# Will this change to a Trainium2 kernel pass its check?

The kernel runs 3 model parts in a row (llama1b, internvit, internlm) on the 8 cores of one Trainium2 chip. It is written with Tile and Bass and kept as a source tree under src/, which a build step joins into one file. The check builds it, runs it in the instruction-level simulator with the race detector on, and compares the outputs with a reference. The source before the change passes.

## The change

~~~diff
--- a/src/common/consts.py
+++ b/src/common/consts.py
@@ -18,9 +18,8 @@
     pool.mark(nc.gpsimd.memset(a.pick[:], 0.0))
     pool.settle()
     for place, value in ((a.kT[64:128], 0.0), (a.kT[64:65], 1.0), (a.qT[64:128], 0.0)):
-        e.at["pads"] = pool.mark(nc.gpsimd.memset(place, value))
+        e.at["pads"] = e.at["fills"] = pool.mark(nc.gpsimd.memset(place, value))
         pool.settle()
-    e.at["fills"] = pool.mark(nc.gpsimd.memset(a.own[:], 0.0))
 def bias_rows(e):
     nc, a, pool = e.nc, e.arena, e.pool
     e.at["half"] = pool.mark(nc.gpsimd.memset(a.half[:], -0.5))
--- a/src/common/env.py
+++ b/src/common/env.py
@@ -2,7 +2,7 @@
 from src.common.banks import Banks
 from src.common.exchange import Exchange
 from src.common.lanes import Gate, Lane
-from src.common.places import SLOTS
+from src.common.places import NOW
 from src.common.stream import Stream
 class Env:
     def __init__(self, tc, ins, outs):
@@ -14,7 +14,7 @@
         self.gates, self.at = [], {}
         self.arena = Arena(nc)
         self.banks = Banks(nc)
-        self.stream = Stream(self, self.arena.slots, SLOTS)
+        self.stream = Stream(self, self.arena.slots, NOW)
         self.exchange = Exchange(self)
     def gate(self, name, tensors):
         g = Gate(self.tc, name, tensors)
--- a/src/common/places.py
+++ b/src/common/places.py
@@ -1,9 +1,11 @@
 from math import prod
 from src.common.names import BF, F32
 SLOT, SLOTS = 8192, 12
+NOW = 10
 TOP = SLOT * SLOTS
 LATE = (TOP + 96448, TOP + 104640, TOP + 22048)
 PLAN = {
+    "hX": (SLOT * NOW, [128, 8, 768], BF),
     "ident": (TOP, [128, 128], BF),
     "mask": (TOP + 256, [128, 128], BF),
     "pick": (TOP + 512, [128, 208], BF),
@@ -34,6 +36,8 @@
     "hTA": (TOP + 22048, [128, 8, 768], BF),
     "silu": (TOP + 34336, [128, 2, 384], F32),
     "pT": (TOP + 37408, [128, 2, 6, 4, 128], BF),
+    "xnX": (TOP + 49696, [128, 2048], BF),
+    "hsX": (TOP + 53792, [128, 16, 3, 16], BF),
     "part": (TOP + 49696, [128, 3, 2048], BF),
     "recvA": (TOP + 61984, [128, 3, 2048], BF),
     "recvB": (TOP + 74272, [128, 3, 2048], BF),
--- a/src/common/stream.py
+++ b/src/common/stream.py
@@ -1,4 +1,4 @@
-SHARING = 29
+SHARING = 26
 class Stream:
     def __init__(self, e, tensors, now):
         self.e, self.tensors, self.gates = e, tensors, {}
--- a/src/common/vectors.py
+++ b/src/common/vectors.py
@@ -22,10 +22,10 @@
         e.at[name] = gate.raise_by(16)
 def load_biases(e):
     rows = e.arena.vecrows
-    e.act.wait(e.at["fills"])
+    e.sp.wait(e.at["fills"])
     gate = e.gate("biases", [rows])
     for name, (at, n) in BIASES.items():
-        e.nc.scalar.dma_start(out=rows[at : at + n, :], in_=e.ins[name][:].rearrange("(k p) -> k p", p=128)).then_inc(gate.sem, 16)
+        e.nc.sync.dma_start(out=rows[at : at + n, :], in_=e.ins[name][:].rearrange("(k p) -> k p", p=128)).then_inc(gate.sem, 16)
         e.at["bias_rows"] = gate.raise_by(16)
 def turn_biases(e):
     a, b = e.arena, e.banks.next(e.pe)
--- a/src/llama/attention.py
+++ b/src/llama/attention.py
@@ -17,7 +17,7 @@
 def output(e, t):
     a = e.arena
     part = a.part[:, t % 3, :]
-    mix.output(e, C, t, view(e.stream.tensor("w_o"), [2, 2048]), part, [e.stream.mark["w_o"]], [e.at.get((f"o{t - 3}", "sent"))])
+    mix.output(e, C, t, view(e.stream.tensor("w_o"), [2, 2048]), part, [e.stream.mark["w_o"]], [e.at[f"o{t - 3}" if t > 2 else "hX", "sent"]])
     if t == C.tiles - 1:
         e.stream.release("w_o", e.at["1part", t, "pe"])
     if t != 3:
--- a/src/llama/config.py
+++ b/src/llama/config.py
@@ -1,4 +1,5 @@
 from src.common.config import Attention
 TILES, WIDTH = 6, 2048
+ROWS = (slice(0, 48), slice(64, 112))
 ATTENTION = Attention("1", 4, TILES, True, "adaa", q="qT", k="kT", v="v", p="pT", mix="mix", mixT="mixT", small="small", reads=1024, inv=16)
 
--- a/src/llama/front.py
+++ b/src/llama/front.py
@@ -3,7 +3,9 @@
 from src.common.names import AF
 from src.common.norm import inv_sqrt
 from src.common.turn import scaled, turn
+from src.llama import own
 from src.llama.config import TILES, WIDTH
+DIRECT = 3
 def factors(e, t):
     nc, a, act = e.nc, e.arena, e.act
     x, ss = e.stream.tensor(("x", t))[:, 0:WIDTH], a.small[:, t : t + 1]
@@ -30,25 +32,32 @@
 def project(e, t):
     queries(e, t)
     keys_values(e, t)
+def tokens(e, t, k):
+    if t < DIRECT:
+        return e.arena.xT[:, t % 2, k, :], e.at["xT", t, k // 8]
+    return own.turned(e, t, k), e.at["hX", "got"]
 def queries(e, t):
-    a, pe = e.arena, e.pe
+    pe = e.pe
     b, wq = e.banks.next(pe), view(e.stream.tensor("w_q"), [16, 256])
     for k in range(16):
-        pe.wait(e.at["xT", t, k // 8], e.stream.mark["w_q", k // 8])
-        e.nc.tensor.matmul(out=b.f[:, 0:256], lhsT=a.xT[:, t % 2, k, :], rhs=wq[:, k, :], start=k == 0, stop=k == 15)
+        x, ready = tokens(e, t, k)
+        pe.wait(ready, e.stream.mark["w_q", k // 8])
+        e.nc.tensor.matmul(out=b.f[:, 0:256], lhsT=x, rhs=wq[:, k, :], start=k == 0, stop=k == 15)
     e.at["q", t] = b
 def keys_values(e, t):
     nc, a, pe, act = e.nc, e.arena, e.pe, e.act
     b, wkv = e.at["q", t], view(e.stream.tensor("w_kv"), [2, 16, 64])
     pe.wait(e.stream.mark["w_kv"])
     for k in range(16):
-        ins = nc.tensor.matmul(out=b.f[:, 256:384], lhsT=a.xT[:, t % 2, k, :], rhs=wkv[:, :, k, :], start=k == 0, stop=k == 15)
+        ins = nc.tensor.matmul(out=b.f[:, 256:384], lhsT=tokens(e, t, k)[0], rhs=wkv[:, :, k, :], start=k == 0, stop=k == 15)
     e.at["qkv", t] = pe.mark(ins)
     if t == TILES - 1:
         e.stream.release("w_q", e.at["qkv", t])
         e.stream.release("w_kv", e.at["qkv", t])
-    act.wait(e.at["qkv", t], e.at["rs", t], e.at.get(("turned", t - 2)))
-    rs = a.small[:, 8 + t : 9 + t]
+        for slot in (10, 11):
+            e.stream.join(slot, e.at["qkv", t])
+    act.wait(e.at["qkv", t], e.at.get(("rs", t)), e.at.get(("turned", t - 2)))
+    rs = a.small[:, 8 + t : 9 + t] if t < DIRECT else 1.0
     e.at["qk", t] = act.mark(nc.scalar.activation(out=a.qk[:, t % 2], in_=b.f[:, 0:320], func=AF.Copy, scale=rs))
     b.free = e.at["v", t] = act.mark(nc.scalar.activation(out=a.v[:, t, 0, 0:64], in_=b.f[:, 320:384], func=AF.Copy, scale=rs))
 
--- a/src/llama/middle.py
+++ b/src/llama/middle.py
@@ -1,27 +1,18 @@
-from concourse import bass
 from src.common import rows, vectors
 from src.common.names import AF, AXIS, OP
 from src.common.norm import inv_sqrt, over_rms
 from src.common.turn import columns, scaled
-from src.llama.config import TILES, WIDTH
-ROWS = (slice(0, 48), slice(64, 112))
-def own(e, pid):
-    nc, a = e.nc, e.arena
-    gate = e.gate("own", [a.own])
+from src.llama.config import ROWS, WIDTH
+def clear(e):
     e.pool.wait(e.at["pick"], e.at["fills"])
     e.pool.settle()
-    e.at["x1_zero"] = e.pool.mark(nc.gpsimd.memset(a.x1[32:64, :], 0.0))
+    e.at["x1_zero"] = e.pool.mark(e.nc.gpsimd.memset(e.arena.x1[32:64, :], 0.0))
     e.pool.settle()
-    e.sp.wait(e.at["fills"])
-    for t in range(TILES):
-        r = rows.first_row(t)
-        nc.sync.dma_start(out=a.own[r : r + 16, :], in_=e.ins["llama1b_x"][bass.ds(pid * 16 + 128 * t, 16), :]).then_inc(gate.sem, 16)
-        e.at["own"] = gate.raise_by(16)
 def residual(e, half):
     nc, a, act, dve = e.nc, e.arena, e.act, e.dve
     rw, recv = ROWS[half], a.recvB if half else a.recvA
     e.pe.wait(e.at["pick"])
-    dve.wait(e.at["own"], e.at["pick"], e.at["x1_zero"])
+    dve.wait(e.at["own", half], e.at["pick"], e.at["x1_zero"])
     sq = a.small[rw, 40:44]
     cols = [slice(512 * q, 512 * q + 512) for q in range(4)]
     for q0 in (0, 2):
--- /dev/null
+++ b/src/llama/own.py
@@ -0,0 +1,34 @@
+from concourse import bass
+from src.common import vectors
+from src.common.names import AF, OP
+from src.common.norm import inv_sqrt, over_rms
+from src.common.rows import first_row
+from src.common.turn import columns
+from src.llama.config import ROWS, WIDTH
+def load(e, lane, pid, half):
+    a = e.arena
+    gate = e.gate(f"own{half}", [a.own])
+    for t in range(3 * half, 3 * half + 3):
+        r = first_row(t)
+        lane.eng.dma_start(out=a.own[r : r + 16, :], in_=e.ins["llama1b_x"][bass.ds(pid * 16 + 128 * t, 16), :]).then_inc(gate.sem, 16)
+        e.at["own", half] = gate.raise_by(16)
+def norm(e, _=0):
+    nc, a, act, rw = e.nc, e.arena, e.act, ROWS[1]
+    ss, rs = a.small[rw, 46:47], a.small[rw, 47:48]
+    act.wait(e.at["own", 1])
+    squared = act.mark(nc.scalar.activation(out=a.xnX[rw, :], in_=a.own[rw, :], func=AF.Square, accum_out=ss))
+    e.at["normedX"] = over_rms(e, a.own, a.xnX, rs, rw, 0, inv_sqrt(e, rs, ss, 1.0 / WIDTH, squared, rw))
+def spread(e, _=0):
+    nc, a, dve, g = e.nc, e.arena, e.dve, vectors.gain(e, "llama1b_g_a")
+    dve.wait(e.at["llama1b_g_a"])
+    def evacuate(b, k0, turned):
+        dve.wait(turned)
+        src = b.b[:].rearrange("p (k n) -> p k n", k=8)[:, :, 0:48].rearrange("p k (s i) -> p k s i", i=16)
+        gain = g[:, k0 : k0 + 8].unsqueeze(2).unsqueeze(3).broadcast_to([128, 8, 3, 16])
+        out = a.hsX[:, :, :, k0 : k0 + 8].rearrange("p i s k -> p k s i")
+        return dve.mark(nc.vector.tensor_tensor(out=out, in0=src, in1=gain, op=OP.mult))
+    last = columns(e, a.xnX, ROWS[1], 16, e.at["normedX"], evacuate)
+    e.exchange.send("hX", a.hX[:], a.hsX[:].rearrange("p i s k -> p (i s k)"), [a.hX, a.hsX], [last], repeat="R p f -> S p R f")
+def turned(e, t, k):
+    return e.arena.hX[:].rearrange("p r (i m) -> p (r i) m", i=16)[:, :, 16 * (t - 3) + k]
+
--- a/src/llama/plan.py
+++ b/src/llama/plan.py
@@ -1,4 +1,5 @@
 from src.common.stream import blocks, features, view
+FIRST = 5
 def loads(ins):
     w = lambda name: ins["llama1b_w_" + name]
     x = lambda t: (("x", t), lambda s: [(s[:, 0:2048], ins["llama1b_x"][128 * t : 128 * t + 128, :])])
@@ -7,7 +8,7 @@
         ("w_q", lambda s: [(view(s, [16, 256])[:, 8 * i : 8 * i + 8], features(w("q")[:, :], 16)[:, 8 * i : 8 * i + 8]) for i in range(2)]),
         x(1),
         ("w_kv", lambda s: [(view(s, [16, 64], 1024 * i), features(w(c)[:, :], 16)) for i, c in enumerate("kv")]),
-        *(x(t) for t in range(2, 6)),
+        x(2),
         ("w_o", lambda s: [(view(s, [2, 2048]), blocks(w("o")[:, :]))]),
     ]
     for j in range(0, 8, 2):
--- a/src/llama/rotary.py
+++ b/src/llama/rotary.py
@@ -1,10 +1,12 @@
 from src.common.names import OP
 from src.common.turn import turn
-def load(e, t):
-    gate = e.gate(f"trig{t}", [e.arena.trig])
+def load(e, lo, hi):
+    gate = e.gate(f"trig{lo}", [e.arena.trig])
     for i, name in enumerate(("cos", "sin")):
-        e.nc.scalar.dma_start(out=e.arena.trig[:, i, t], in_=e.ins["llama1b_" + name][128 * t : 128 * t + 128, :]).then_inc(gate.sem, 16)
-        e.at["trig", t] = gate.raise_by(16)
+        src = e.ins["llama1b_" + name][128 * lo : 128 * hi, :].rearrange("(t p) n -> p t n", p=128)
+        e.nc.sync.dma_start(out=e.arena.trig[:, i, lo:hi], in_=src).then_inc(gate.sem, 16)
+        done = gate.raise_by(16)
+    e.at.update({("trig", t): done for t in range(lo, hi)})
 def products(e, t):
     nc, a, dve, pool = e.nc, e.arena, e.dve, e.pool
     qk, ra, rb = a.qk[:, t % 2], a.rot_a, a.rot_b
--- a/src/llama/tail.py
+++ b/src/llama/tail.py
@@ -2,7 +2,7 @@
 from src.common.stream import view
 from src.common.matmul import share
 from src.common.names import OP
-from src.llama.middle import ROWS
+from src.llama.config import ROWS
 PIECE_PLACE = (("partL", 0), ("partL", 1), ("partR", 0), ("partR", 1), ("partL", 2), ("partL", 0), ("partL", 1))
 PIECE_SEND = ("r0", "r0", "r2", "r2", "r4", "r5", "r5")
 LEFT_SENDS = ((0, 2), (2, 4), (4, 5))
--- a/src/orders.py
+++ b/src/orders.py
@@ -1,6 +1,6 @@
 ATTENTION1 = """
-    f0 F0 q0 f1 F1 k0 R0 Q1 h0 H0 R1 F2 f2 F3 f3 S0 h1 Q2 D0 H1 F4 f4 M0 R2 Q3 h2 H2 S1 S2 D1 T0 M1 Q4 R3 D2 h3 H3 V0 M2 T1 X0 S3 D3 V1
-    T2 R4 W0 X1 V2 W1 X2 F5 f5 W2 h4 q5 H4 M3 k5 S4 R5 D4 T3 h5 V3 H5 M4 X3 A0 E0 w3 W3 B0 T4 S5 D5 V4 M5 X4 T5 W4 V5 X5 W5"""
+    F0 N0 q0 P0 f0 F1 k0 f1 R0 Q1 h0 H0 R1 F2 f2 S0 h1 Q2 D0 H1 M0 R2 S1 D1 T0 Q3 h2 H2 S2 M1 Q4 R3 D2 h3 H3 V0 M2 T1 X0 S3 D3 V1
+    T2 R4 W0 X1 V2 W1 X2 W2 h4 q5 H4 M3 k5 S4 R5 D4 T3 h5 V3 H5 M4 X3 A0 E0 w3 W3 B0 T4 S5 D5 V4 M5 X4 T5 W4 V5 X5 W5"""
 HIDDEN = "G0 G1 G2 A1 E1 G3 g4 B1 u4 G5 G6 G7 I0 I1 I2 I3 I4 I5 I6 I7"
 HAND_OVER = "L1 L2 L3 L4 L5 a0 n0 R0 p0 r2 a1 n1 r3 r4 p1 b0"
 LAYER2 = "r5 Q0 R3 Q1 v0 S0 D0 S1 S2"
--- a/src/schedule.py
+++ b/src/schedule.py
@@ -6,19 +6,17 @@
 from src.common.sections import section
 from src.internlm import plan as lm_plan
 from src.internvit import plan as iv_plan
-from src.llama import plan, rotary
-FIRST_LOADS = 13
+from src.llama import own, plan, rotary
 def start(e):
     loads = [*plan.loads(e.ins), *iv_plan.loads(e.ins), *lm_plan.loads(e.ins)]
-    e.stream.want(*loads[:FIRST_LOADS])
+    e.stream.want(*loads[: plan.FIRST])
+    rotary.load(e, 0, 3)
     vectors.load_gains(e, ["llama1b_g_a"], e.nc.scalar)
+    own.load(e, e.act, e.nc.scalar.partition_id(), 1)
     warm.start(e, 12)
-    rotary.load(e, 0)
     e.nc.scalar.preload_act_table_set(steps.EXP)
-    rotary.load(e, 1)
     consts.fill(e)
-    rotary.load(e, 2)
-    return loads[FIRST_LOADS:]
+    return loads[plan.FIRST :]
 def in_flight(*parts):
     return [way + part for way in ("got_", "sent_") for part in parts]
 def run(tc, ins, outs):
@@ -27,14 +25,14 @@
     e.y = rank0.buffers(nc, BF)
     queues = {mybir.EngineType.SP, mybir.EngineType.Activation}
     with tc.manual_schedule(engines=queues):
-        with section(e, "main", ["load32", "load33", "load34"]):
+        with section(e, "main", ["load29", "load30", "load31"]):
             held = start(e)
             pid = nc.sync.partition_id()
             steps.run_early(e, orders.ATTENTION1 + " " + orders.HIDDEN, pid, held)
             steps.run_late(e, orders.HAND_OVER)
             steps.run_late(e, orders.LAYER2)
         rank0.store(e, nc.sync, pid, "y0", (1, 6))
-        with section(e, "layer2", ["load36", *in_flight("y1a", "y1b")]):
+        with section(e, "layer2", ["load33", *in_flight("y1a", "y1b")]):
             steps.run_late(e, orders.LAYER2B)
         rank0.store(e, nc.sync, pid, "y0", (0, 6), rank0.RIGHT)
         rank0.store(e, nc.sync, pid, "y0", (0, 1))
--- a/src/steps.py
+++ b/src/steps.py
@@ -11,9 +11,9 @@
 from src.internvit import project as iv_project
 from src.internvit import tail as iv_tail
 from src.internvit import up as iv_up
-from src.llama import attention, front, hidden, middle, rotary, tail
+from src.llama import attention, front, hidden, middle, own, rotary, tail
 EARLY = {
-    "F": front.columns, "f": front.factors, "Q": front.project, "q": front.queries, "k": front.keys_values, "R": rotary.products,
+    "N": own.norm, "P": own.spread, "F": front.columns, "f": front.factors, "Q": front.project, "q": front.queries, "k": front.keys_values, "R": rotary.products,
     "h": rotary.sums, "H": rotary.heads, "S": attention.scores, "D": attention.maxima,
     "M": attention.max_rows, "T": attention.weights, "V": attention.values, "X": attention.columns, "W": attention.output,
     "A": middle.residual, "E": middle.scale, "B": middle.spread, "G": lambda e, j: hidden.run(e, 0, j), "I": lambda e, j: hidden.run(e, 1, j),
@@ -27,26 +27,31 @@
     "b": rank0.part, "w": warm.keep, "y": lm_front.norm, "z": lm_front.spread, "K": lm_up.run, "J": lm_down.run, "O": lm_tail.run,
 }
 EXP, GELU, SILU = "natural_log_exp_and_others", "gelu_apprx_tanh_and_others", "silu_and_others"
+def more(e, held, n, mark):
+    e.sp.wait(mark)
+    e.stream.want(*held[:n])
+    del held[:n]
 def after_early(e, step, pid, held):
-    if step == "F0":
-        for t in (3, 4, 5):
-            rotary.load(e, t)
-    elif step == "k0":
+    if step == "k0":
         consts.picker(e)
-    elif step == "F3":
+    elif step == "F2":
+        rotary.load(e, 3, 6)
         vectors.load_biases(e)
         vectors.load_gains(e, [n for n in vectors.GAINS if n != "llama1b_g_a"], e.nc.sync)
+        more(e, held, 3, e.at["hX", "got"])
     elif step == "Q2":
         consts.bias_rows(e)
     elif step == "W0":
-        middle.own(e, pid)
+        middle.clear(e)
+        own.load(e, e.sp, pid, 0)
         vectors.turn_biases(e)
-    if step == "B0":
+    elif step == "A0":
+        more(e, held, 2, e.at["o2", "got"])
+    elif step == "B0":
         attention.send(e, 3)
-    if step in ("B0", "B1"):
-        now = held[:4] if step == "B0" else held[4:]
-        e.sp.wait(e.at["h" + step[1], "got"])
-        e.stream.want(*now)
+        more(e, held, 4, e.at["h0", "got"])
+    elif step == "B1":
+        more(e, held, len(held), e.at["h1", "got"])
     elif step == "W5":
         through = [lane.last() for lane in (e.pe, e.act, e.dve, e.pool)]
         e.stream.join(12, *through)
~~~

## Review

The diff puts hX into the PLAN of src/common/places.py, and xnX and hsX beside part. Which byte ranges do these tiles share with other tiles, and which tiles are declared there?

~~~text
$ cat -n src/common/places.py | sed -n '1,80p'
1	from math import prod
2	from src.common.names import BF, F32
3	SLOT, SLOTS = 8192, 12
4	TOP = SLOT * SLOTS
5	LATE = (TOP + 96448, TOP + 104640, TOP + 22048)
6	PLAN = {
7	    "ident": (TOP, [128, 128], BF),
8	    "mask": (TOP + 256, [128, 128], BF),
9	    "pick": (TOP + 512, [128, 208], BF),
10	    "cols": (TOP + 928, [128, 8], F32),
11	    "gains": (TOP + 960, [128, 80], BF),
12	    "z": (TOP + 1312, [128, 2, 4, 65], BF),
13	    "small": (TOP + 2368, [128, 48], F32),
14	    "eps": (TOP + 2560, [128, 1], F32),
15	    "small2": (TOP + 112832, [128, 64], F32),
16	    "biased": (TOP + 113088, [128, 128], BF),
17	    "bias49": (TOP + 113344, [128, 32], BF),
18	    "half": (TOP + 113408, [128, 1], F32),
19	    "x1": (TOP + 2592, [128, 2048], F32),
20	    "own": (TOP + 10784, [128, 2048], BF),
21	    "y0": (TOP + 10784, [128, 2048], BF),
22	    "xn": (TOP + 14880, [128, 2048], BF),
23	    "junk": (TOP + 14880, [128, 2048], BF),
24	    "xn2": (TOP + 14880, [128, 1024], BF),
25	    "brow": (TOP + 16928, [33, 1024], BF),
26	    "hs": (TOP + 18976, [128, 2, 16, 48], BF),
27	    "vecrows": (TOP + 18976, [128, 128], BF),
28	    "hs2a": (TOP + 18976, [128, 8, 32], BF),
29	    "hs2b": (TOP + 19488, [128, 8, 48], BF),
30	    "hs3a": (TOP + 20256, [128, 8, 16], BF),
31	    "hs3b": (TOP + 20512, [128, 8, 64], BF),
32	    "hs4": (TOP + 21536, [128, 16, 16], BF),
33	    "blank": (TOP + 22048, [128, 512], BF),
34	    "hTA": (TOP + 22048, [128, 8, 768], BF),
35	    "silu": (TOP + 34336, [128, 2, 384], F32),
36	    "pT": (TOP + 37408, [128, 2, 6, 4, 128], BF),
37	    "part": (TOP + 49696, [128, 3, 2048], BF),
38	    "recvA": (TOP + 61984, [128, 3, 2048], BF),
39	    "recvB": (TOP + 74272, [128, 3, 2048], BF),
40	    "xT": (TOP + 86560, [128, 2, 16, 128], BF),
41	    "qkT": (TOP + 94752, [128, 5, 768], BF),
42	    "v": (TOP + 102432, [128, 6, 1, 65], BF),
43	    "qk": (TOP + 103232, [128, 2, 5, 64], F32),
44	    "rot_a": (TOP + 105792, [128, 5, 64], F32),
45	    "rot_b": (TOP + 107072, [128, 5, 64], F32),
46	    "turned": (TOP + 108352, [128, 2, 5, 64], BF),
47	    "trig": (TOP + 109632, [128, 3, 6, 32], BF),
48	    "mix": (TOP + 110784, [128, 2, 4, 64], BF),
49	    "mixT": (TOP + 111808, [128, 2, 2, 128], BF),
50	    "hTB": (TOP + 37408, [128, 8, 768], BF),
51	    "hid": (TOP + 49696, [128, 8, 768], BF),
52	    "partL": (TOP + 61984, [128, 5, 1024], BF),
53	    "recvL": (TOP + 72224, [128, 5, 1024], BF),
54	    "recvR": (TOP + 22048, [128, 7, 1024], BF),
55	    "flat": (TOP + 91680, [128, 1024], BF),
56	    "h2Ta": (TOP + 36384, [128, 8, 256], BF),
57	    "h2Tb": (TOP + 40480, [128, 8, 384], BF),
58	    "v2": (TOP + 46624, [128, 5, 2, 65], BF),
59	    "v2T": (TOP + 47936, [128, 640], BF),
60	    "mix2": (TOP + 47936, [128, 2, 2, 64], BF),
61	    "mix2T": (TOP + 48448, [128, 2, 1, 128], BF),
62	    "q2T": (TOP + 82464, [128, 2, 640], BF),
63	    "k2T": (TOP + 85024, [128, 2, 640], BF),
64	    "p2T": (TOP + 66080, [128, 2, 5, 2, 128], BF),
65	    "part2": (TOP + 36384, [128, 5, 1024], BF),
66	    "recv2": (TOP + 72224, [128, 5, 1024], BF),
67	    "wo2": (TOP + 87584, [128, 1024], BF),
68	    "partR": (TOP + 89632, [128, 2, 1024], BF),
69	    "x1b": (TOP + 87584, [128, 1024], F32),
70	    "h3Ta": (TOP + 93728, [128, 8, 128], BF),
71	    "h3Tb": (TOP + 36384, [128, 8, 512], BF),
72	    "hid2": (TOP + 82464, [128, 4, 640], BF),
73	    "recvM": (TOP + 46624, [128, 1, 1024], BF),
74	    "partM": (TOP + 61984, [128, 5, 1024], BF),
75	    "y1": (TOP + 91680, [128, 1024], BF),
76	    "h4T": (TOP + 49696, [128, 8, 256], BF),
77	    "recv4a": (TOP + 53792, [128, 8, 96], BF),
78	    "recv4b": (TOP + 55328, [128, 8, 96], BF),
79	    "y4": (TOP + 56864, [128, 128], BF),
80	    "part4a": (TOP + 57888, [128, 8, 96], BF),
~~~

In src/common/places.py the new xnX takes part's first row of 4096 bytes and hsX 1536 bytes of its second; hX takes bytes 81920 to 94208 in slots 10 and 11. The diff's src/llama/attention.py replaces a wait for part. How does its output use part, and when are parts sent?

~~~text
$ cat -n src/llama/attention.py | sed -n '1,50p'
1	from src.common import mix, softmax
2	from src.common.stream import view
3	from src.common.rows import BY_ROWS
4	from src.llama.config import ATTENTION as C
5	def scores(e, t):
6	    softmax.scores(e, C, t, [e.at["heads", t], e.at["mask"], e.at["pads"]])
7	def maxima(e, t):
8	    softmax.maxima(e, C, t)
9	def max_rows(e, t):
10	    softmax.max_rows(e, C, t)
11	def weights(e, t):
12	    softmax.weights(e, C, t)
13	def values(e, t):
14	    mix.values(e, C, t)
15	def columns(e, t):
16	    mix.columns(e, C, t)
17	def output(e, t):
18	    a = e.arena
19	    part = a.part[:, t % 3, :]
20	    mix.output(e, C, t, view(e.stream.tensor("w_o"), [2, 2048]), part, [e.stream.mark["w_o"]], [e.at.get((f"o{t - 3}", "sent"))])
21	    if t == C.tiles - 1:
22	        e.stream.release("w_o", e.at["1part", t, "pe"])
23	    if t != 3:
24	        send(e, t)
25	def send(e, t):
26	    a = e.arena
27	    dst = a.recvB if t > 2 else a.recvA
28	    after = [e.at["1part", t, q] for q in range(4)]
29	    e.exchange.send(f"o{t}", dst[:, t % 3 : t % 3 + 1, :], a.part[:, t % 3 : t % 3 + 1, :], [dst, a.part], after, **BY_ROWS)
~~~

The PLAN lines showed hX over the region of slots 10 and 11, and the diff passes NOW to Stream in place of SLOTS. How does src/common/stream.py give slots out, how does join guard them, and what does SHARING decide?

~~~text
$ cat -n src/common/stream.py | sed -n '1,80p'
1	SHARING = 29
2	class Stream:
3	    def __init__(self, e, tensors, now):
4	        self.e, self.tensors, self.gates = e, tensors, {}
5	        self.queue, self.free, self.slot_of, self.mark, self.n = [], [(s, ()) for s in range(now)], {}, {}, 0
6	        self.touched = set()
7	    def want(self, *loads):
8	        self.queue += loads
9	        self.feed()
10	    def feed(self):
11	        e = self.e
12	        while self.queue and self.free:
13	            key, parts = self.queue.pop(0)
14	            s, marks = self.free.pop(0)
15	            self.n += 1
16	            e.sp.wait(*marks)
17	            if self.n > SHARING or s not in self.gates:
18	                self.gates[s] = e.gate(f"load{self.n:02d}", [self.tensors[s]])
19	            gate = self.gates[s]
20	            how = {} if key[0] == "x" or key in ("w_q", "w_kv", "w_o") else dict(max_dma_last_dim=2048)
21	            for i, (out, src) in enumerate(parts(self.tensors[s])):
22	                if i and key == "w_q":
23	                    gate = e.gate(f"load{self.n:02d}b", [self.tensors[s]])
24	                e.nc.sync.dma_start(out=out, in_=src, **how).then_inc(gate.sem, 16)
25	                self.mark[key] = self.mark[key, i] = gate.raise_by(16)
26	            self.slot_of[key] = s
27	            self.touched.add(s)
28	    def tensor(self, key):
29	        self.touched.add(self.slot_of[key])
30	        return self.tensors[self.slot_of[key]]
31	    def release(self, key, *marks):
32	        self.free.append((self.slot_of[key], marks))
33	        self.feed()
34	    def join(self, slot, *marks):
35	        self.free.append((slot, marks))
36	        self.feed()
37	def view(slot, shape, at=0):
38	    n = 1
39	    for s in shape:
40	        n *= s
41	    names = "abcd"[: len(shape)]
42	    return slot[:, at : at + n].rearrange(f"p ({' '.join(names)}) -> p {' '.join(names)}", **dict(zip(names, shape)))
43	def features(w, k):
44	    return w.rearrange("(p k) n -> p k n", k=k)
45	def blocks(w):
46	    return w.rearrange("(k p) n -> p k n", p=128)
~~~

src/llama/attention.py line 20 hands the wait for part to mix.output; src/common/stream.py lines 12 to 18 give slots in order, with waits on sp and a new gate once n passes SHARING. Where are output, share, over_rms, columns, send and the gates defined in src?

~~~text
$ grep -rnE 'def (output|share|over_rms|inv_sqrt|columns|send|gate|turn|raise_by|section|run_early|settle|wait|mark|last)\b|share\(|\.gate\(' src
src/llama/tail.py:13:    e.at["down"], done = share(e, pairs, dst, (e.act, e.dve)[q % 2], free)
src/llama/front.py:17:def columns(e, t):
src/llama/attention.py:15:def columns(e, t):
src/llama/attention.py:17:def output(e, t):
src/llama/attention.py:25:def send(e, t):
src/llama/middle.py:10:    gate = e.gate("own", [a.own])
src/llama/hidden.py:10:def gate(e, half, j):
src/llama/rotary.py:4:    gate = e.gate(f"trig{t}", [e.arena.trig])
src/internvit/down.py:13:        e.at["down2", u, q] = share(e, pairs, part[:, cols], (e.act, e.dve)[q], free)[1]
src/internvit/down.py:14:def send(e, lo, hi):
src/internvit/fold.py:6:    gate, row = e.gate(ls, [a.flat, a.brow]), a.brow[32 * i : 32 * i + 1, :]
src/internvit/fold.py:16:        gate, w = e.gate("wo2", [a.wo2]), a.wo2[:].unsqueeze(1)
src/internvit/fold.py:26:    gate = e.gate("bias rows", [a.y0, a.brow])
src/internvit/attention.py:14:def columns(e, u):
src/internvit/attention.py:16:def output(e, u):
src/internvit/attention.py:18:def send(e, lo, hi):
src/common/mix.py:20:def columns(e, c, t):
src/common/mix.py:28:def output(e, c, t, wo, part, ready=(), free=()):
src/common/mix.py:34:        e.at[c.tag + "part", t, "pe"], e.at[c.tag + "part", t, q] = share(e, pairs, part[:, cols], e.act if lane == "a" else e.dve, free)
src/common/turn.py:2:def turn(e, bank, pieces, width=128):
src/common/turn.py:9:def columns(e, src, rows, blocks, ready, evacuate):
src/common/norm.py:2:def inv_sqrt(e, out, x, scale, ready, rows=slice(0, 128)):
src/common/norm.py:26:def over_rms(e, x, out, rs, rw, cut, ready, free=()):
src/common/rank0.py:33:    got, sent = e.gate("got_" + name, [out]), e.gate("sent_" + name, [])
src/common/sections.py:4:def section(e, name, in_flight=()):
src/common/stream.py:18:                self.gates[s] = e.gate(f"load{self.n:02d}", [self.tensors[s]])
src/common/stream.py:23:                    gate = e.gate(f"load{self.n:02d}b", [self.tensors[s]])
src/common/lanes.py:4:    def mark(self, ins):
src/common/lanes.py:8:    def last(self):
src/common/lanes.py:10:    def settle(self):
src/common/lanes.py:12:    def wait(self, *marks):
src/common/lanes.py:22:    def raise_by(self, n):
src/common/vectors.py:20:        gate = e.gate(name, [e.arena.gains])
src/common/vectors.py:26:    gate = e.gate("biases", [rows])
src/common/env.py:19:    def gate(self, name, tensors):
src/common/matmul.py:8:def share(e, pairs, dst, lane, free=()):
src/common/exchange.py:5:    def send(self, name, out, src, tensors, after, repeat=None, rearrange=None, **sizes):
src/common/exchange.py:7:        got, sent = e.gate("got_" + name, tensors[:1]), e.gate("sent_" + name, tensors[1:])
src/common/exchange.py:18:        gate, said = e.gate("credit_" + name, []), e.gate("said_" + name, [])
src/steps.py:20:    "g": lambda e, j: hidden.gate(e, 0, j), "u": lambda e, j: hidden.up(e, 0, j), "w": warm.keep,
(41 lines in all)
~~~

The earlier read of src/llama/attention.py showed that mix.output gets the list with the sent mark. Which engine or engines take that wait before writing part, and does the wait stand ahead of each write in src/common/mix.py?

~~~text
$ cat -n src/common/mix.py | sed -n '1,60p'
1	from src.common.matmul import share
2	from src.common.names import OP
3	from src.common.turn import turn
4	def values(e, c, t, ready=(), free=()):
5	    nc, a, pe, dve = e.nc, e.arena, e.pe, e.dve
6	    p, v, n = getattr(a, c.p), getattr(a, c.v), t + 1 if c.causal else c.tiles
7	    b = e.banks.next(pe)
8	    pe.wait(e.at[c.tag + "exp", t], *ready)
9	    for h in range(c.heads):
10	        for r in range(n):
11	            ins = nc.tensor.matmul(out=b.f[:, 65 * h : 65 * h + 65], lhsT=p[:, t % 2, r, h, :], rhs=v[:, r, h % v.shape[2], :], start=r == 0, stop=r == n - 1)
12	    e.at[c.tag + "values", t] = pe.mark(ins)
13	    o = b.f[:, 0 : 65 * c.heads].rearrange("p (h n) -> p h n", h=c.heads)
14	    at = c.inv + c.heads * (t % 2)
15	    inv = getattr(a, c.small)[:, at : at + c.heads].unsqueeze(2)
16	    dve.wait(e.at[c.tag + "values", t], e.at.get((c.tag + "mix", t - 2)))
17	    dve.wait(dve.mark(nc.vector.reciprocal(out=inv, in_=o[:, :, 64:65])), e.at.get((c.tag + "mixT", t - 2)), *free)
18	    halves, heads = (lambda x: x.rearrange("p (e j) n -> p e j n", e=2)), getattr(a, c.mix)[:, t % 2].rearrange("p (j e) n -> p e j n", e=2)
19	    b.free = e.at[c.tag + "mix", t] = dve.mark(nc.vector.tensor_tensor(out=heads, in0=halves(o[:, :, 0:64]), in1=halves(inv).broadcast_to([128, 2, c.heads // 2, 64]), op=OP.mult))
20	def columns(e, c, t):
21	    a, dve, mix, mixT = e.arena, e.dve, getattr(e.arena, c.mix), getattr(e.arena, c.mixT)
22	    b = e.banks.next(e.pe)
23	    e.pe.wait(e.at[c.tag + "mix", t])
24	    n = c.heads // 2
25	    e.at[c.tag + "mixT", t] = turn(e, b, [mix[:, t % 2, 2 * j : 2 * j + 2, :] for j in range(n)])
26	    dve.wait(e.at[c.tag + "mixT", t], e.at.get((c.tag + "part", t - 2, "pe")))
27	    b.free = e.at[c.tag + "mixed", t] = dve.mark(dve.copy(mixT[:, t % 2], b.b[:, 0 : 128 * n].rearrange("p (j n) -> p j n", j=n)))
28	def output(e, c, t, wo, part, ready=(), free=()):
29	    mixT = getattr(e.arena, c.mixT)
30	    e.pe.wait(e.at[c.tag + "mixed", t], *ready)
31	    for q, lane in enumerate(c.out_lanes):
32	        cols = slice(512 * q, 512 * q + 512)
33	        pairs = [(mixT[:, t % 2, j, :], wo[:, j, cols]) for j in range(c.heads // 2)]
34	        e.at[c.tag + "part", t, "pe"], e.at[c.tag + "part", t, q] = share(e, pairs, part[:, cols], e.act if lane == "a" else e.dve, free)
~~~

The wait list of output may reach one engine or several. What does the sharing helper in src/common/matmul.py do with it, as src/llama/tail.py in the diff imports share from that file?

~~~text
$ cat -n src/common/matmul.py | sed -n '1,50p'
1	from src.common.names import AF
2	def chain(e, out, pairs, start=True, stop=True):
3	    last = len(pairs) - 1
4	    for i, (lhsT, rhs, *marks) in enumerate(pairs):
5	        e.pe.wait(*marks)
6	        ins = e.nc.tensor.matmul(out=out, lhsT=lhsT, rhs=rhs, start=start and i == 0, stop=stop and i == last)
7	    return e.pe.mark(ins)
8	def share(e, pairs, dst, lane, free=()):
9	    rows = dst.shape[0]
10	    b = e.banks.next(e.pe)
11	    done = chain(e, b.f[0:rows, 0 : dst.shape[1]], pairs)
12	    lane.wait(done, *free)
13	    b.free = lane.mark(lane.copy(dst, b.f[0:rows, 0 : dst.shape[1]]))
14	    return done, b.free
15	def product(e, gate, up, silu, out, view, free_silu=(), free_out=()):
16	    nc, act, dve = e.nc, e.act, e.dve
17	    (bg, mg), (bu, mu) = gate, up
18	    act.wait(mg, *free_silu)
19	    bg.free = act.mark(nc.scalar.activation(out=silu, in_=bg.f[:, 0:384], func=AF.Silu))
20	    dve.wait(mu, bg.free, *free_out)
21	    bu.free = dve.mark(nc.vector.tensor_mul(out=out, in0=view(bu.f[:, 0:384]), in1=view(silu)))
22	    return bu.free
~~~

src/common/matmul.py line 12 makes each copying lane wait on the free marks ahead of its write, for each q in src/common/mix.py line 31. What do the sent and got marks of src/common/exchange.py mean, and which engine issues the send?

~~~text
$ cat -n src/common/exchange.py | sed -n '1,50p'
1	from src.common.names import ALL
2	class Exchange:
3	    def __init__(self, e):
4	        self.e, self.first, self.sent = e, True, []
5	    def send(self, name, out, src, tensors, after, repeat=None, rearrange=None, **sizes):
6	        e = self.e
7	        got, sent = e.gate("got_" + name, tensors[:1]), e.gate("sent_" + name, tensors[1:])
8	        e.pool.wait(*after, *self.sent[:-3])
9	        extra = dict(bir_kernel_barrier=ALL) if self.first else {}
10	        self.first = False
11	        kind = dict(repeat=repeat) if repeat else dict(rearrange=rearrange)
12	        e.nc.gpsimd.remote_dma_broadcast_einops(out, src, remote_sem=got.sem, local_sem=sent.sem, sizes=sizes or None, **kind, **extra)
13	        e.at[name, "got"] = got.raise_by(16)
14	        e.at[name, "sent"] = sent.raise_by(e.nc.gpsimd.remote_dma_broadcast_local_sem_inc)
15	        self.sent.append(e.at[name, "sent"])
16	    def credit(self, name, buffers, after):
17	        e = self.e
18	        gate, said = e.gate("credit_" + name, []), e.gate("said_" + name, [])
19	        e.pool.wait(*after)
20	        word = e.nc.gpsimd.remote_sem_update_broadcast(gate.sem, said.sem, replica_group_size=8, release=buffers)
21	        e.at[name] = gate.raise_by(word.ins.remote_sem_inc())
22	        e.at[name, "sent"] = said.raise_by(word.ins.local_sem_inc())
~~~

The lines of src/common/stream.py showed feed putting waits on sp. In src/common/sections.py, what does a section do with the gates that it names as in flight?

~~~text
$ cat -n src/common/sections.py | sed -n '1,40p'
1	from contextlib import contextmanager
2	from src.common.lanes import Gate
3	@contextmanager
4	def section(e, name, in_flight=()):
5	    before = {lane.name: lane.count for lane in e.lanes}
6	    e.gates.clear()
7	    e.stream.touched.clear()
8	    e.arena.touched.clear()
9	    done = {}
10	    with e.tc.tile_critical(name=name, done=done):
11	        yield
12	        on_its_own = [g for g in e.gates if g.name.startswith(tuple(in_flight))]
13	        for g in e.gates:
14	            if g in on_its_own:
15	                done[g.sem, g.count] = [t[:] for t in g.tensors] if g.name.startswith("got_y") else []
16	            elif all(lane.seen.get(g.sem.num, 0) < g.count for lane in e.lanes):
17	                e.sp.wait((g.sem, g.count))
18	        placed = [t[:] for t in e.arena.touched.values()]
19	        wide = [*placed, e.banks.tensor[:], *(e.stream.tensors[s][:] for s in sorted(e.stream.touched))]
20	        for lane in e.lanes:
21	            if lane is e.pool or lane is e.sp:
22	                waited = [g for g in e.gates if g.name.startswith("got_y") and g not in on_its_own and lane.seen.get(g.sem.num, 0) >= g.count]
23	                covered = {t.name: t for g in waited for t in g.tensors}
24	                tensors = [t[:] for t in covered.values()]
25	            else:
26	                tensors = wide
27	            if lane.count > before[lane.name]:
28	                lane.settle()
29	            elif lane is not e.sp:
30	                continue
31	            end = Gate(e.tc, f"{name}_{lane.name}", tensors)
32	            lane.eng.sem_inc(end.sem, 1)
33	            done[end.raise_by(1)] = end.tensors
~~~

The orders in the diff add N0 between F0 and q0, and P0 between q0 and f0. What does after_early in src/steps.py do at its steps, so that the queue of sp and the streams can be followed?

~~~text
$ cat -n src/steps.py | sed -n '14,93p'
14	from src.llama import attention, front, hidden, middle, rotary, tail
15	EARLY = {
16	    "F": front.columns, "f": front.factors, "Q": front.project, "q": front.queries, "k": front.keys_values, "R": rotary.products,
17	    "h": rotary.sums, "H": rotary.heads, "S": attention.scores, "D": attention.maxima,
18	    "M": attention.max_rows, "T": attention.weights, "V": attention.values, "X": attention.columns, "W": attention.output,
19	    "A": middle.residual, "E": middle.scale, "B": middle.spread, "G": lambda e, j: hidden.run(e, 0, j), "I": lambda e, j: hidden.run(e, 1, j),
20	    "g": lambda e, j: hidden.gate(e, 0, j), "u": lambda e, j: hidden.up(e, 0, j), "w": warm.keep,
21	}
22	LATE = {
23	    "L": tail.left, "a": tail.sum_left, "n": iv_front.norm, "p": iv_front.spread, "R": lambda e, i: (tail.right(e, 2 * i), tail.right(e, 2 * i + 1)), "r": tail.right, "Y": tail.sum_right,
24	    "Q": iv_project.run, "v": iv_project.value_rows, "S": iv_attention.scores, "D": iv_attention.maxima, "M": iv_attention.max_rows,
25	    "T": iv_attention.weights, "V": iv_attention.values, "X": iv_attention.columns, "W": iv_attention.output,
26	    "N": iv_middle.norm, "P": iv_middle.spread, "U": iv_up.run, "G": iv_down.run, "Z": iv_tail.run,
27	    "b": rank0.part, "w": warm.keep, "y": lm_front.norm, "z": lm_front.spread, "K": lm_up.run, "J": lm_down.run, "O": lm_tail.run,
28	}
29	EXP, GELU, SILU = "natural_log_exp_and_others", "gelu_apprx_tanh_and_others", "silu_and_others"
30	def after_early(e, step, pid, held):
31	    if step == "F0":
32	        for t in (3, 4, 5):
33	            rotary.load(e, t)
34	    elif step == "k0":
35	        consts.picker(e)
36	    elif step == "F3":
37	        vectors.load_biases(e)
38	        vectors.load_gains(e, [n for n in vectors.GAINS if n != "llama1b_g_a"], e.nc.sync)
39	    elif step == "Q2":
40	        consts.bias_rows(e)
41	    elif step == "W0":
42	        middle.own(e, pid)
43	        vectors.turn_biases(e)
44	    if step == "B0":
45	        attention.send(e, 3)
46	    if step in ("B0", "B1"):
47	        now = held[:4] if step == "B0" else held[4:]
48	        e.sp.wait(e.at["h" + step[1], "got"])
49	        e.stream.want(*now)
50	    elif step == "W5":
51	        through = [lane.last() for lane in (e.pe, e.act, e.dve, e.pool)]
52	        e.stream.join(12, *through)
53	        e.stream.join(13, *through)
54	    elif step == "I0":
55	        tail.clear(e)
56	        iv_fold.run(e, 0, [e.at["columns", 1]])
57	    elif step == "I4":
58	        iv_fold.run(e, 1, [e.at["fold", 0]])
59	    elif step == "I7":
60	        e.at["hTB free"] = e.pe.last()
61	        e.nc.scalar.preload_act_table_set(EXP)
62	SENDS = {
63	    "L2": lambda e: tail.send_left(e, 0), "L4": lambda e: tail.send_left(e, 1), "L5": lambda e: tail.send_left(e, 2),
64	    "b0": lambda e: tail.send_right(e, 0, 2), "r7": lambda e: tail.send_right(e, 2, 4), "P0": lambda e: tail.send_right(e, 4, 5),
65	    "W0": lambda e: iv_attention.send(e, 0, 1), "W2": lambda e: iv_attention.send(e, 1, 3), "W4": lambda e: iv_attention.send(e, 3, 5),
66	    "G0": lambda e: (iv_down.send(e, 0, 1), tail.send_right(e, 5, 7)), "G2": lambda e: iv_down.send(e, 1, 3), "G4": lambda e: iv_down.send(e, 3, 5),
67	}
68	TABLES = {"N1": GELU, "U3": SILU}
69	def after_late(e, step):
70	    halves = {"R": f"r{2 * int(step[1:]) + 1}"}.get(step[0], step)
71	    if halves in SENDS:
72	        SENDS[halves](e)
73	    if step in TABLES:
74	        e.nc.scalar.preload_act_table_set(TABLES[step])
75	    if step == "r10":
76	        e.exchange.credit("part2 free", [e.arena.h3Tb[:]], [e.at[o, "sent"] for o in ("o20", "o21", "o23")])
77	    if step == "L2":
78	        iv_front.ones(e)
79	        iv_fold.biases(e)
80	    elif step == "p1":
81	        for q in range(2):
82	            e.stream.release(("w_down", q), e.at["down"], e.at["h21", "got"])
83	    elif step == "Q1":
84	        e.stream.release("w2_qkv", e.at["qkv2", 1])
85	    elif step == "r13":
86	        e.exchange.credit("hid free", [t[:] for t in (e.arena.h4T, e.arena.recv4a, e.arena.recv4b, e.arena.y4)], [e.at["down"]])
87	    elif step == "G0":
88	        e.stream.join(14, e.at["y0 right", 0], e.at["y0 right", 1], e.at["m0", "got"])
89	    elif step == "G4":
90	        e.stream.release("w2_up", e.at["m3", "got"])
91	    elif step == "b2":
92	        lm_down.residual(e)
93	def run_early(e, order, pid, held):
~~~

src/steps.py lines 30 to 53 hold the stream of loads and the old hooks; in the sections, gates named in flight stay open. src/llama/own.py of the diff writes a.small columns 46 and 47, and the diff of src/common/consts.py drops the fill of own. Which lines use small, own, fills, vecrows or eps, or transpose by width?

~~~text
$ grep -rnE 'small\[|a\.own|"fills"|a\.vecrows|eps|width|transpose|"squared"|"rs"|blank|Banks|% len' src
src/llama/front.py:9:    x, ss = e.stream.tensor(("x", t))[:, 0:WIDTH], a.small[:, t : t + 1]
src/llama/front.py:11:    e.at["squared", t] = act.mark(nc.scalar.activation(out=a.junk[:], in_=x, func=AF.Square, accum_out=ss))
src/llama/front.py:12:    e.at["rs", t] = inv_sqrt(e, a.small[:, 8 + t : 9 + t], ss, 1.0 / WIDTH, e.at["squared", t])
src/llama/front.py:15:    if ("squared", t) in e.at and ("x turned", t) in e.at:
src/llama/front.py:16:        e.stream.release(("x", t), e.at["x turned", t], e.at["squared", t])
src/llama/front.py:50:    act.wait(e.at["qkv", t], e.at["rs", t], e.at.get(("turned", t - 2)))
src/llama/front.py:51:    rs = a.small[:, 8 + t : 9 + t]
src/llama/middle.py:10:    gate = e.gate("own", [a.own])
src/llama/middle.py:11:    e.pool.wait(e.at["pick"], e.at["fills"])
src/llama/middle.py:15:    e.sp.wait(e.at["fills"])
src/llama/middle.py:18:        nc.sync.dma_start(out=a.own[r : r + 16, :], in_=e.ins["llama1b_x"][bass.ds(pid * 16 + 128 * t, 16), :]).then_inc(gate.sem, 16)
src/llama/middle.py:25:    sq = a.small[rw, 40:44]
src/llama/middle.py:34:            b.free = dve.mark(nc.vector.tensor_tensor(out=a.x1[rw, cols[q]], in0=b.f[rows.home(rw, i), :], in1=a.own[rw, cols[q]], op=OP.add))
src/llama/middle.py:38:    total = dve.mark(nc.vector.tensor_reduce(out=a.small[rw, 44:45], in_=sq, axis=AXIS.X, op=OP.add))
src/llama/middle.py:39:    e.at["rs1", half] = inv_sqrt(e, a.small[rw, 45:46], a.small[rw, 44:45], 1.0 / WIDTH, total, rw)
src/llama/middle.py:42:    e.at["normed1", half] = over_rms(e, e.arena.x1, e.arena.xn, e.arena.small[rw, 45:46], rw, 640, e.at["rs1", half], [e.at.get(("columns", half - 1))])
src/internvit/spread.py:7:    n, width = 8 // len(names), src.shape[2]
src/internvit/spread.py:14:            part = slice(n * width * i, n * width * (i + 1))
src/schedule.py:2:from src import orders, steps
src/schedule.py:17:    e.nc.scalar.preload_act_table_set(steps.EXP)
src/schedule.py:33:            steps.run_early(e, orders.ATTENTION1 + " " + orders.HIDDEN, pid, held)
src/schedule.py:34:            steps.run_late(e, orders.HAND_OVER)
src/schedule.py:35:            steps.run_late(e, orders.LAYER2)
src/schedule.py:38:            steps.run_late(e, orders.LAYER2B)
src/schedule.py:45:            steps.run_late(e, orders.LAYER3)
src/common/turn.py:2:def turn(e, bank, pieces, width=128):
src/common/turn.py:5:        at = bank.b[0 : piece.free_size(), width * i : width * i + n]
src/common/turn.py:7:        ins = e.nc.tensor.transpose(out=at, in_=piece, identity=e.arena.ident[lo : lo + n, lo : lo + n])
src/common/norm.py:4:    act.wait(ready, e.at["eps"])
src/common/norm.py:5:    act.wait(act.mark(nc.scalar.activation(out=out, in_=x, func=AF.Ln, scale=scale, bias=e.arena.eps[rows, :])))
src/common/rank0.py:16:    return {name: nc.dram_tensor(f"{name}_all", [end - first, 8, 16, width], dtype) for name, (first, end, width) in BUFFERS.items()}
src/common/warm.py:3:    e.pe.wait(e.dve.mark(e.nc.vector.memset(a.blank[:], 0.0)))
src/common/warm.py:6:        ins = e.nc.tensor.matmul(out=b.f[:], lhsT=a.blank[:, 0:128], rhs=a.blank[:], start=True, stop=True)
src/common/banks.py:5:class Banks:
src/common/consts.py:13:    e.at["eps"] = pool.mark(nc.gpsimd.memset(a.eps[:], 1e-6))
src/common/consts.py:16:    for place, value in ((a.z, 0.0), (a.v[:, :, :, 64:65], 1.0), (a.vecrows, 0.0)):
src/common/consts.py:23:    e.at["fills"] = pool.mark(nc.gpsimd.memset(a.own[:], 0.0))
src/common/vectors.py:24:    rows = e.arena.vecrows
src/common/vectors.py:25:    e.act.wait(e.at["fills"])
src/common/vectors.py:33:    e.dve.wait(e.pe.mark(e.nc.tensor.transpose(out=b.b[:, 0:128], in_=a.vecrows[:], identity=a.ident[:])))
(45 lines in all)
~~~

The diff puts f0 and f1 after F0 and F1, as the old order did for f2 and f3. Does src/llama/front.py release the x slot, or read it, in a way that needs factors ahead of columns?

~~~text
$ cat -n src/llama/front.py | sed -n '1,55p'
1	from src.common import vectors
2	from src.common.stream import view
3	from src.common.names import AF
4	from src.common.norm import inv_sqrt
5	from src.common.turn import scaled, turn
6	from src.llama.config import TILES, WIDTH
7	def factors(e, t):
8	    nc, a, act = e.nc, e.arena, e.act
9	    x, ss = e.stream.tensor(("x", t))[:, 0:WIDTH], a.small[:, t : t + 1]
10	    act.wait(e.stream.mark["x", t])
11	    e.at["squared", t] = act.mark(nc.scalar.activation(out=a.junk[:], in_=x, func=AF.Square, accum_out=ss))
12	    e.at["rs", t] = inv_sqrt(e, a.small[:, 8 + t : 9 + t], ss, 1.0 / WIDTH, e.at["squared", t])
13	    release(e, t)
14	def release(e, t):
15	    if ("squared", t) in e.at and ("x turned", t) in e.at:
16	        e.stream.release(("x", t), e.at["x turned", t], e.at["squared", t])
17	def columns(e, t):
18	    a, pe, dve = e.arena, e.pe, e.dve
19	    x, loaded = e.stream.tensor(("x", t))[:, 0:WIDTH], e.stream.mark["x", t]
20	    block, g = x.rearrange("p (f k) -> p k f", k=16), vectors.gain(e, "llama1b_g_a")
21	    for h in range(2):
22	        b = e.banks.next(pe)
23	        pe.wait(loaded, e.at["ident"])
24	        turned = turn(e, b, [block[:, 8 * h + k, :] for k in range(8)])
25	        dve.wait(turned, e.at["llama1b_g_a"], e.at.get(("qkv", t - 2)))
26	        out, ks = a.xT[:, t % 2, 8 * h : 8 * h + 8, :], slice(8 * h, 8 * h + 8)
27	        b.free, e.at["xT", t, h] = scaled(e, out, b.b[:].rearrange("p (k n) -> p k n", n=128), g[:, ks])
28	    e.at["x turned", t] = turned
29	    release(e, t)
30	def project(e, t):
31	    queries(e, t)
32	    keys_values(e, t)
33	def queries(e, t):
34	    a, pe = e.arena, e.pe
35	    b, wq = e.banks.next(pe), view(e.stream.tensor("w_q"), [16, 256])
36	    for k in range(16):
37	        pe.wait(e.at["xT", t, k // 8], e.stream.mark["w_q", k // 8])
38	        e.nc.tensor.matmul(out=b.f[:, 0:256], lhsT=a.xT[:, t % 2, k, :], rhs=wq[:, k, :], start=k == 0, stop=k == 15)
39	    e.at["q", t] = b
40	def keys_values(e, t):
41	    nc, a, pe, act = e.nc, e.arena, e.pe, e.act
42	    b, wkv = e.at["q", t], view(e.stream.tensor("w_kv"), [2, 16, 64])
43	    pe.wait(e.stream.mark["w_kv"])
44	    for k in range(16):
45	        ins = nc.tensor.matmul(out=b.f[:, 256:384], lhsT=a.xT[:, t % 2, k, :], rhs=wkv[:, :, k, :], start=k == 0, stop=k == 15)
46	    e.at["qkv", t] = pe.mark(ins)
47	    if t == TILES - 1:
48	        e.stream.release("w_q", e.at["qkv", t])
49	        e.stream.release("w_kv", e.at["qkv", t])
50	    act.wait(e.at["qkv", t], e.at["rs", t], e.at.get(("turned", t - 2)))
51	    rs = a.small[:, 8 + t : 9 + t]
52	    e.at["qk", t] = act.mark(nc.scalar.activation(out=a.qk[:, t % 2], in_=b.f[:, 0:320], func=AF.Copy, scale=rs))
53	    b.free = e.at["v", t] = act.mark(nc.scalar.activation(out=a.v[:, t, 0, 0:64], in_=b.f[:, 320:384], func=AF.Copy, scale=rs))
~~~

front.py line 15 releases x only when both marks exist, so either order holds; middle.py line 34 reads own in the rows of rw, and columns 40 to 45 of small miss 46 and 47. How do over_rms with cut 0 and the common columns helper order their writes and lay out blocks?

~~~text
$ grep -rnE 'cut|evacuate|\brw\b|def columns|turn\(|blocks|for h in|inv_sqrt|e\.banks\.next|\.free = |return act|return dve|range\(8\)|def next|self\.banks|self\.n\b|done' src/common
src/common/mix.py:7:    b = e.banks.next(pe)
src/common/mix.py:9:    for h in range(c.heads):
src/common/mix.py:19:    b.free = e.at[c.tag + "mix", t] = dve.mark(nc.vector.tensor_tensor(out=heads, in0=halves(o[:, :, 0:64]), in1=halves(inv).broadcast_to([128, 2, c.heads // 2, 64]), op=OP.mult))
src/common/mix.py:20:def columns(e, c, t):
src/common/mix.py:22:    b = e.banks.next(e.pe)
src/common/mix.py:25:    e.at[c.tag + "mixT", t] = turn(e, b, [mix[:, t % 2, 2 * j : 2 * j + 2, :] for j in range(n)])
src/common/mix.py:27:    b.free = e.at[c.tag + "mixed", t] = dve.mark(dve.copy(mixT[:, t % 2], b.b[:, 0 : 128 * n].rearrange("p (j n) -> p j n", j=n)))
src/common/turn.py:2:def turn(e, bank, pieces, width=128):
src/common/turn.py:9:def columns(e, src, rows, blocks, ready, evacuate):
src/common/turn.py:10:    block = src[:, 0 : 128 * blocks].rearrange("p (f k) -> p k f", k=blocks)
src/common/turn.py:12:    for k0 in range(0, blocks, 8):
src/common/turn.py:13:        b = e.banks.next(e.pe)
src/common/turn.py:14:        b.free = evacuate(b, k0, turn(e, b, [block[rows, k0 + k, :] for k in range(8)]))
src/common/norm.py:2:def inv_sqrt(e, out, x, scale, ready, rows=slice(0, 128)):
src/common/norm.py:6:    return act.mark(nc.scalar.activation(out=out, in_=out, func=AF.Exp, scale=-0.5))
src/common/norm.py:7:def layer_norm(e, halves, rw, cuts, free):
src/common/norm.py:9:    st, mv = a.small2[rw, 0:12].rearrange("p (a n) -> p a n", n=6), a.small2[rw, 12:14]
src/common/norm.py:10:    rs, shift = a.small2[rw, 14:15], a.small2[rw, 15:16]
src/common/norm.py:15:    m = inv_sqrt(e, rs, mv[:, 1:2], 1.0, dve.mark(nc.vector.bn_aggr(out=mv, in_=st)), rw)
src/common/norm.py:20:        out, cut = a.xn2[rw, 512 * i : 512 * i + 512], cuts[i]
src/common/norm.py:21:        if cut:
src/common/norm.py:22:            left = dve.mark(nc.vector.tensor_scalar(out=out[:, 0:cut], in0=x[:, 0:cut], scalar1=mv[:, 0:1], scalar2=rs, op0=OP.subtract, op1=OP.mult))
src/common/norm.py:23:        if cut < 512:
src/common/norm.py:24:            right = act.mark(nc.scalar.activation(out=out[:, cut:512], in_=x[:, cut:512], func=AF.Identity, scale=rs, bias=shift))
src/common/norm.py:26:def over_rms(e, x, out, rs, rw, cut, ready, free=()):
src/common/norm.py:30:    if cut:
src/common/norm.py:32:        left = act.mark(nc.scalar.activation(out=out[rw, 0:cut], in_=x[rw, 0:cut], func=AF.Copy, scale=rs))
src/common/norm.py:33:    return left, dve.mark(nc.vector.tensor_scalar(out=out[rw, cut:end], in0=x[rw, cut:end], scalar1=rs, scalar2=None, op0=OP.mult))
src/common/rank0.py:3:ENGINES = {rank: 16 if rank < 4 else 8 for rank in range(8)}
src/common/rank0.py:21:        all_blocks = (a.y2l, a.y2r)[side]
src/common/rank0.py:22:        dst = lambda rank: all_blocks[0:96, 128 * rank : 128 * rank + 128]
src/common/rank0.py:23:        return f"y2{'ab'[side]}", all_blocks, [(dst, a.y2[0:96, side, :])], [("y2", side)]
src/common/rank0.py:24:    name, buffer, blocks, marks = PARTS[i]
src/common/rank0.py:26:    for lo, hi, cols in blocks:
src/common/warm.py:4:    b = e.banks.next(e.pe)
src/common/warm.py:7:    b.free = e.pe.mark(ins)
src/common/warm.py:9:    a, b = e.arena, e.banks.next(e.pe)
src/common/warm.py:12:    b.free = e.pe.mark(ins)
src/common/sections.py:9:    done = {}
src/common/sections.py:10:    with e.tc.tile_critical(name=name, done=done):
(78 lines in all)
~~~

norm.py line 33 writes xnX on dve after the act mark chain when cut is 0, and turn.py lines 10 to 14 give blocks of 128 columns, as hsX expects. The bank count, the names of in-flight loads and the arena's slot addresses were not read and stay open with small weight. Does the changed kernel pass?

## Verdict

1. The change normalises tiles 3 to 5 from own rows and broadcasts them into hX instead of loading x3 to x5.
2. Shared bytes weigh most: xnX and hsX (TOP+49696, TOP+53792) lie in part's rows 0 and 1. For t below 3 the old free mark was None. Now output waits for hX sent; mix.py 31 to 34 passes it for each q, and matmul.py 12 waits on act or dve before each copy. The send waits for the dve evacuation, which follows the transposes of xnX, so the sent mark also covers xnX.
3. hX spans 81920 to 94208, slots 10 and 11. Stream starts with ten slots (stream.py 5); join adds those two with qkv 5, after PE waited for hX got and read hX.
4. The own fill is gone, but residual (middle.py 34) reads the rows of rw, which the two loads cover. Square and over_rms are chained by marks; small 46 and 47 miss 40 to 45.
5. front.py 15 and 16 accepts f after F. turn.py 10 to 14 matches hsX and the index 16(t-3)+k.
6. sp waits for hX got at F2, after P0 has been issued; its inputs, own half 1 on act and the gains, do not need sp there. The loads asked for come to 10 by A0 and 14 by B0, each three fewer than the 13 and 17 before, as x3 to x5 are dropped.
7. Open: bank rotation while q0 is held, and load29 to load31, which agree with three fewer loads; both likely hold.

Forecast: passes.

## The check

~~~text
tile_stack_llama1b_internvit_internlm.py: 51 modules, 1528 lines
Relative error of output 0 in the simulator: 4.124e-03
Relative error of output 1 in the simulator: 5.459e-03
Relative error of output 2 in the simulator: 6.619e-03
1 passed
~~~

## What the pass rests on

The check passed on the changed kernel, with relative errors of 4.124e-03, 5.459e-03 and 6.619e-03, but it does not show which wait carries it. The sent mark of hX in src/llama/attention.py guards the source bytes of the send. Does the kernel still pass when that mark is taken out for t below 3?

hsX takes 1536 bytes from TOP+53792, the start of row 1 of part, and the hX send reads them. Line 12 of src/common/matmul.py puts the hX sent mark ahead of each copy into part for t below 3, on act or dve. Without it the copies of output 1 have no wait on that send's completion: the got mark that the PE takes counts arrivals at this core, not the reads of hsX for the other cores. The race detector should then find a write of part unordered with the send's read of hsX.

~~~diff
--- a/src/llama/attention.py
+++ b/src/llama/attention.py
@@ -17,7 +17,7 @@
 def output(e, t):
     a = e.arena
     part = a.part[:, t % 3, :]
-    mix.output(e, C, t, view(e.stream.tensor("w_o"), [2, 2048]), part, [e.stream.mark["w_o"]], [e.at[f"o{t - 3}" if t > 2 else "hX", "sent"]])
+    mix.output(e, C, t, view(e.stream.tensor("w_o"), [2, 2048]), part, [e.stream.mark["w_o"]], [e.at.get((f"o{t - 3}", "sent"))])
     if t == C.tiles - 1:
         e.stream.release("w_o", e.at["1part", t, "pe"])
     if t != 3:
~~~

Data race: the race detector likely reports a RaceCondition between a copy into row 1 of part, on act or dve, and the hX send's read of hsX.

~~~text
tile_stack_llama1b_internvit_internlm.py: 51 modules, 1528 lines
E   concourse.bass_interp.WorkerRaceCondition: Worker process crashed during simulation: 1 (exit code 1), 2 (exit code 1), 3 (exit code 1), 4 (exit code 1), 5 (exit code 1), 6 (exit code 1), 7 (exit code 1), 8 (exit code 1)
E   Worker 1 raised bass_rust.RaceCondition: Single-core race (core 0)
E   WRITE(timed_kernel/part_142) without proper synchronization with prior op READ(timed_kernel/hsX_141) that updates sent_hX to 16, but this WRITE only waited on sent_hX >= 0. The prior op reads the source of core 0's remote-DMA group 0: 5 of 8 directions arrived; core 0 semaphore 115: arrival value 2, this WRITE is ordered after 16; core 6 semaphore 115: arrival value 12, this WRITE is ordered after 0; core 2 semaphore 115: arrival value 12, this WRITE is ordered after 0; core 3 semaphore 115: arrival value 12, this WRITE is ordered after 0; core 4 semaphore 115: arrival value 12, this WRITE is ordered after 0 (semaphore values counted in increments since the start of the program).
E   Prior Instruction I-326 :  PL RemoteDMABroadcastHostgenTriggerAnt out=[dt.bfloat16@timed_kernel/hX_109_set:[[6144, 128], [1, 6144]]] in=[dt.bfloat16@timed_kernel/hsX_141_set:[[768, 128], [1, 768]]] contiguous_bytes=1536 remote_sem=115 remote_sem_name=got_hX local_sem_update=SyncUpdate(sync_type='semaphore', id=116, ant_name='sent_hX', update_mode='sem-add-imm', update_value=16, update_reg=None) src_stride_d=0 src_stride_i=262144 src_stride_j=0 dst_stride_s=1536 dst_stride_i=262144 dst_stride_j=0 dim_i=128 dim_j=1 dst_shared=False cce=0 cce_dtype=0 replica_group_size=8 port_peer_only=False  layer=timed_kernel
E   Current Instruction I-859 : ACT TensorCopy wait:S[pe]>=48 out=[dt.bfloat16@timed_kernel/part_142_set+2048:[[6144, 128], [1, 512]]] in=[dt.float32@banks_set+3584:[[4096, 128], [1, 512]]]  update:S[act]++1 layer=timed_kernel
E   Prior READ AP: PhysicalAccessPattern(ap=[[768, 128], [1, 768]], offset=0, dtype=dt.bfloat16, dynamic_ap_info=None, memref='timed_kernel/hsX_141', memsetref='timed_kernel/hsX_141_set', shape_register=None, bass_ap=None)
E   Current WRITE AP: PhysicalAccessPattern(ap=[[6144, 128], [1, 512]], offset=2048, dtype=dt.bfloat16, dynamic_ap_info=None, memref='timed_kernel/part_142', memsetref='timed_kernel/part_142_set', shape_register=None, bass_ap=None)
E   Shadow view of prior READ:185
E   Shadow view of current WRITE:567
E   Prior Instruction Traceback:
E     File "test_sim_stack_llama1b_internvit_internlm.py", line 1161, in test_tile_stack_llama1b_internvit_internlm
E       _rtest()
E     File "test_sim_stack_llama1b_internvit_internlm.py", line 867, in test_tile_stack_llama1b_internvit_internlm
E       _ret = tile_stack_llama1b_internvit_internlm_kernel(tc, ins, outs)
E     File "src/main.py:6, in tile_stack_llama1b_internvit_internlm_kernel
E       schedule__run(tc, ins, outs)
E     File "src/schedule.py:31, in schedule__run
E       steps__run_early(e, orders__ATTENTION1 + " " + orders__HIDDEN, pid, held)
E     File "src/steps.py:100, in steps__run_early
E       steps__EARLY[step[0]](e, int(step[1]))
E     File "src/llama/own.py:31, in llama_own__spread
E       e.exchange.send("hX", a.hX[:], a.hsX[:].rearrange("p i s k -> p (i s k)"), [a.hX, a.hsX], [last], repeat="R p f -> S p R f")
E     File "src/common/exchange.py:12, in send
E       e.nc.gpsimd.remote_dma_broadcast_einops(out, src, remote_sem=got.sem, local_sem=sent.sem, sizes=sizes or None, **kind, **extra)
E     File "concourse/bass.py", line 830, in remote_dma_broadcast_einops
E   Current Instruction Traceback:
E     File "test_sim_stack_llama1b_internvit_internlm.py", line 1161, in test_tile_stack_llama1b_internvit_internlm
E       _rtest()
E     File "test_sim_stack_llama1b_internvit_internlm.py", line 867, in test_tile_stack_llama1b_internvit_internlm
E       _ret = tile_stack_llama1b_internvit_internlm_kernel(tc, ins, outs)
E     File "src/main.py:6, in tile_stack_llama1b_internvit_internlm_kernel
E       schedule__run(tc, ins, outs)
E     File "src/schedule.py:31, in schedule__run
E       steps__run_early(e, orders__ATTENTION1 + " " + orders__HIDDEN, pid, held)
E     File "src/steps.py:100, in steps__run_early
E       steps__EARLY[step[0]](e, int(step[1]))
E     File "src/llama/attention.py:20, in llama_attention__output
E       common_mix__output(e, llama_config__ATTENTION, t, common_stream__view(e.stream.tensor("w_o"), [2, 2048]), part, [e.stream.mark["w_o"]], [e.at.get((f"o{t - 3}", "sent"))])
E     File "src/common/mix.py:34, in common_mix__output
...
E     File "src/common/lanes.py:18, in copy
E       return (self.eng.copy if self.name == "act" else self.eng.tensor_copy)(out=out, in_=in_)
E   caused by RuntimeError: in instruction I-859: OpDebugInfo(OpDebugInfoData { op_name: None, tensorizer_id: None, filename: Some("tile_stack_llama1b_internvit_internlm.py"), lineno: Some(196), bass_funcname: Some("common_lanes__Lane.copy"), kernel_name: Some("test_tile_stack_llama1b_internvit_internlm:timed_kernel"), 
E   (The other workers' errors are in this exception's `raised`, and on stderr.)
1 failed
~~~

## Why

The pass rests in part on src/llama/attention.py line 20, which hands the sent mark of hX to mix.output for t below 3; at line 12 of src/common/matmul.py the copying lane waits on it before its copy into part. In src/common/places.py, hsX starts where row 1 of part starts, and the hX send reads hsX. With the mark removed, worker 1 reported a RaceCondition: an ACT TensorCopy into part at element offset 2048 was ordered only after sent_hX >= 0, while the send raises sent_hX to 16. The runs do not isolate the mark for rows 0 and 2, slots 10 and 11, the split of own or the load order. Where an earlier send had read bytes of a row of part, the versions that passed made later copies into that row wait for its sent mark; the one without hX's mark raced.

Read before the verdict: src/common/places.py:1-80, src/llama/attention.py:1-50, src/common/stream.py:1-80, src/common/mix.py:1-60, src/common/matmul.py:1-50, src/common/exchange.py:1-50, src/common/sections.py:1-40, src/steps.py:14-93, src/llama/front.py:1-55.
